# Will this change to a Trainium2 kernel pass its check?

The kernel runs 3 model parts in a row (loftr, wavlm, wan) on the 8 cores of one Trainium2 chip. It is written with Tile and Bass and kept as a source tree under src/, which a build step joins into one file. The check builds it, runs it in the instruction-level simulator with the race detector on, and compares the outputs with a reference. The source before the change passes.

## The change

~~~diff
--- a/src/loftr/attention.py
+++ b/src/loftr/attention.py
@@ -1,5 +1,6 @@
 from src.common.exchange import SWAP_COLUMNS
 from src.common.types import ACT, ALU, BF16, PART
+from src.common.warm import NS
 from src.loftr.config import FLOOR, TILES
 from src.loftr.qkv import GROUPS, Qkv, biases
 HEADS = ((0, slice(0, 64)), (1, slice(64, 128)))
@@ -116,6 +117,7 @@
     q.values(2)
     a.divide(0)
     a.values(1)
+    k.warm.fill(2 * NS)
     a.scores(2)
     a.roots(1)
     a.states(2)
--- a/src/loftr/config.py
+++ b/src/loftr/config.py
@@ -12,6 +12,6 @@
 )
 OWN_VECTORS = (("loftr_b_q", 1, 128, own_heads), ("loftr_b_k", 1, 128, own_heads))
 ROW_BIASES = ("b_o", "b_mdown", "b_mup")
-N_ROWS = 4
+N_ROWS = 128
 SHARDS = {}
 
--- a/src/loftr/load.py
+++ b/src/loftr/load.py
@@ -13,6 +13,7 @@
         k.nc.sync.dma_start(out=tile[:], in_=k.ins["loftr_x"][PART * i : PART * i + PART, :])
 def rows(k, batch):
     k.live["loftr.x"] = x = k.sbuf("loftr.x")
+    k.nc.gpsimd.memset(x[:], 0.0)
     for i in range(TILES):
         batch.add(x, x[CHUNK * i : CHUNK * i + CHUNK, :], k.ins["loftr_x"][own_tokens(k.pids[batch.queue], i), :])
 def small(k, batch):
--- a/src/loftr/mlp.py
+++ b/src/loftr/mlp.py
@@ -5,6 +5,7 @@
 from src.common.pipe import copy
 from src.common.transpose import columns_with_gain, rows_to_columns
 from src.common.types import ACT, ALU, BF16
+from src.common.warm import NS
 from src.loftr.config import EPS, N_ROWS, ROW_BIASES, TILES, TOKENS
 CHUNKS = (slice(0, 384), slice(384, 768))
 def row_index(name):
@@ -15,9 +16,10 @@
     t["loftr.x2_ps"] = banks = [k.psum([TOKENS, 384]) for _ in CHUNKS]
     for ps, at in zip(banks, CHUNKS):
         pick, row = row_bias(k, rows, N_ROWS, row_index("b_o"), at.start, at.stop, TOKENS)
-        started = accumulate(nc, ps[:], [(pick, row), (k.consts.ident[0:TOKENS, 0:TOKENS], x[:, at])], stop=False)
+        started = accumulate(nc, ps[:], [(pick, row), (k.consts.ident[:, 0:TOKENS], x[:, at])], stop=False)
     k.mark("loftr.mix + 1 us", started)
     start_up(k)
+    k.warm.fill(5 * NS)
     raw = k.small("ln80_raw", [TOKENS, 2, nc.vector.BN_STATS_DIM])
     for n, (ps, at) in enumerate(zip(banks, CHUNKS)):
         accumulate(nc, ps[:], [(mix[:, i, :], w[:, i, at]) for i in range(6)], start=False)
--- a/src/loftr/plan.py
+++ b/src/loftr/plan.py
@@ -12,7 +12,7 @@
     Buf("loftr.b_v", (128,), BF16, "start", "loftr.attn"),
     Buf("loftr.causal", (128,), BF16, "start", "loftr.attn"),
     Buf("loftr.x_all", (D,), BF16, "start", "loftr.attn", bufs=TILES),
-    Buf("loftr.x", (D,), BF16, "start", "loftr.out", rows=TOKENS),
+    Buf("loftr.x", (D,), BF16, "start", "loftr.out"),
     Buf("loftr.junk", (D,), BF16, "loftr.qkv", "loftr.qkv"),
     Buf("loftr.hT", (6, TILES * PART), BF16, "loftr.qkv", "loftr.attn"),
     Buf("loftr.e", (256,), F32, "loftr.qkv", "loftr.attn", bufs=4),
--- a/src/schedule.py
+++ b/src/schedule.py
@@ -31,7 +31,7 @@
         batch("tables", "sync", other_tables, wavlm_load.positions), fill(1),
     ),
     "loftr.up": (tables(GELU), mlp.up),
-    "loftr.down": (mlp.down, tables(LOGS), mlp.rows, turn_vectors, wavlm_load.gains, rope.tables),
+    "loftr.down": (mlp.down, tables(LOGS), mlp.rows, turn_vectors, wavlm_load.gains, rope.tables, fill(0.43)),
     "wavlm.qkv": (
         load("wavlm.w_o", "wavlm.w_up", "wavlm.w_down", "wan.w_mod/a", "wan.w_ck"), wavlm_qkv.qkv,
     ),
@@ -47,7 +47,7 @@
     ),
     "wavlm.mlp": (wavlm_mlp.mlp, close, opened("wan.x"), tables(LOGS)),
     "wan.mod": (
-        memory.values, load("wan.w_mod:1/b", "wan.w_v", "wan.w_up|0", "wan.w_up|2"), memory.key_roots, memory.scale_keys,
+        memory.values, load("wan.w_mod:1/b", "wan.w_v", "wan.w_up|0", "wan.w_up|2"), memory.key_roots, memory.scale_keys, fill(0.65),
     ),
     "wan.memory": (),
     "wavlm.reduce": (step(wavlm_mlp.reduce, fold.gain_and_bias),),
@@ -70,16 +70,16 @@
     "wan.rope": (rope.query_scale,),
     "wan.attn": (wan_attention.attend,),
     "wan.gates": (
-        arrived("wan.cv_hbm", "wan.ck_hbm"), load("wan.w_cq|1", "wan.w_cq|3"), memory.fetch, close,
-        load("wan.w_co|0", "wan.w_co|2", "wan.w_co|1", "wan.w_co|3", "wan.w_up|3"),
-        opened("wan.h2"), mod.gate2, step(mod.gain, 4), fill(1),
+        mod.gate2, arrived("wan.cv_hbm", "wan.ck_hbm"), load("wan.w_cq|1", "wan.w_cq|3"), memory.fetch, close,
+        load("wan.w_co|0", "wan.w_co|2", "wan.w_co|1", "wan.w_co|3", "wan.w_up|3", "wan.w_down"),
+        opened("wan.h2"), step(mod.gain, 4), fill(1),
     ),
     "wan.out": (wan_out.out_projection,),
     "wan.queries": (cross.queries,),
     "wan.cross": (cross.cross,),
     "wan.crossout": (wan_out.cross_out,),
     "wan.gather": (
-        wan_out.gather_rows, close, fetched("wan.h2b"), load("wan.w_down"),
+        wan_out.gather_rows, close, fetched("wan.h2b"),
         opened("wan.parts"), mlp.send_output, enter.send_output, tables(GELU),
         mod.gate5, wan_mlp.bias_rows, fill(2.2),
     ),
--- a/src/wan/load.py
+++ b/src/wan/load.py
@@ -7,8 +7,8 @@
     Load("wan.w_mod:1/b", share=(768, 3072), gate="wavlm.parts + 3 us"), Load("wan.w_v", own=256), Load("wan.w_up|0"), Load("wan.w_up|2"),
     Load("wan.w_o|0", gate="wan.xT"), Load("wan.w_o|1", piece=768),
     Load("wan.w_o|2", gate="wan.stat_q_all"), Load("wan.w_o|3"), Load("wan.w_cq|0"), Load("wan.w_cq|2", piece=768), Load("wan.w_up|1"),
-    Load("wan.w_cq|1", gate="wan.mix_all"), Load("wan.w_cq|3"), *(Load(f"wan.w_co|{q}") for q in (0, 2, 1, 3)),
-    Load("wan.w_up|3"), Load("wan.w_down", rows=HTILE),
+    Load("wan.w_cq|1", gate="wan.mix + 1 us"), Load("wan.w_cq|3"), *(Load(f"wan.w_co|{q}") for q in (0, 2, 1, 3)),
+    Load("wan.w_up|3"), Load("wan.w_down", rows=HTILE, piece=384),
 ]
 def small(k, batch):
     nc, ins, t = k.nc, k.ins, k.live
--- a/src/wan/mod.py
+++ b/src/wan/mod.py
@@ -44,7 +44,9 @@
                 for part in (high, low):
                     lhs = part[:, f : f + 1].to_broadcast([128, TOKENS])
                     k.nc.tensor.matmul(ps[p, n, :], lhs, k.consts.ident, start=part is high, stop=part is low)
-        k.nc.vector.tensor_copy(gate[:, 384 * c : 384 * c + 384], ps[:].rearrange("p n c -> p (n c)"))
+        one = k.nc.vector.tensor_copy(gate[:, 384 * c : 384 * c + 384], ps[:].rearrange("p n c -> p (n c)"))
+        if c == 0:
+            k.mark("wan.mix + 1 us", one)
 def gate5(k):
     high, low = _two_parts(k, 5)
     k.live["wan.gate5"] = gate = k.sbuf("wan.gate5")
--- a/src/wan/plan.py
+++ b/src/wan/plan.py
@@ -16,7 +16,7 @@
     *quarters("cq", D, *[("wan.qk", "wan.queries"), ("wan.gates", "wan.queries")] * 2),
     *quarters("co", D, *[("wan.gates", "wan.crossout")] * 4),
     *quarters("up", HIDDEN, *[(first, "wan.up") for first in ("wan.mod", "wan.qk", "wan.mod", "wan.gates")]),
-    Buf("wan.w_down", (HTILES, D), BF16, "wan.gather", "wan.down"),
+    Buf("wan.w_down", (HTILES, D), BF16, "wan.gates", "wan.down"),
 ]
 EARLY = [
     Buf("wan.rows", (D,), BF16, "start", "wan.reduce"),
--- a/src/wavlm/attention.py
+++ b/src/wavlm/attention.py
@@ -28,6 +28,7 @@
         for head in range(2):
             for key in range(2):
                 k.nc.tensor.transpose(turned[:, head, key, :], p[:, head, key * 128 : (key + 1) * 128], k.consts.ident)
+        k.warm.fill(2 * NS if u == 3 else 0)
     def copy(self, u):
         b, i = divmod(u, 2)
         if i == 0:
--- a/src/wavlm/load.py
+++ b/src/wavlm/load.py
@@ -3,6 +3,7 @@
 from src.common.halves import HALVES
 from src.common.linear import row_pick
 from src.common.stream import Load
+from src.common.types import PART
 from src.wavlm.config import HALF, ROW_BIASES, ROW_GAINS, TOKENS
 LOADS = [Load(f"wavlm.w_{name}", own=128) for name in "qkv"] + [Load("wavlm.w_o", gate="loftr.y"), Load("wavlm.w_up"), Load("wavlm.w_down")]
 def small(k, batch):
@@ -13,6 +14,7 @@
         batch.add(rows, rows[i : i + 1, :], ins["wavlm_" + name].rearrange("(o c) -> o c", o=1))
     batch.add(rows, rows[2:3, 0:128], ins["wavlm_b_v"].rearrange("(o c) -> o c", o=1)[:, own_heads(k.pids[batch.queue], 128)])
     t["wavlm.gain_rows"] = gains = k.sbuf("wavlm.gain_rows")
+    nc.gpsimd.memset(gains[:], 0.0)
     for i, name in enumerate(ROW_GAINS):
         batch.add(gains, gains[i : i + 1, :], ins["wavlm_" + name].rearrange("(o c) -> o c", o=1))
     t["wavlm.kp"] = kp = k.sbuf("wavlm.kp")
@@ -23,7 +25,7 @@
         ps = k.psum([128, HALF])
         for h, p in HALVES:
             row = k.live["wavlm.gain_rows"][:, HALF * h : HALF * (h + 1)]
-            k.nc.tensor.matmul(ps[p, :], row_pick(k, len(ROW_GAINS), i, TOKENS), row, start=True, stop=True)
+            k.nc.tensor.matmul(ps[p, :], row_pick(k, PART, i, TOKENS), row, start=True, stop=True)
         k.nc.scalar.copy(gains[:, i, :], ps[:])
 def positions(k, batch):
     k.live["wavlm.pos"] = pos = k.sbuf("wavlm.pos")
--- a/src/wavlm/plan.py
+++ b/src/wavlm/plan.py
@@ -9,7 +9,7 @@
     Buf("wavlm.w_up", (6, HIDDEN), BF16, "wavlm.qkv", "wavlm.mlp"),
     Buf("wavlm.w_down", (3, D), BF16, "wavlm.qkv", "wavlm.mlp"),
     Buf("wavlm.rows", (D,), BF16, "start", "wavlm.reduce"),
-    Buf("wavlm.gain_rows", (D,), BF16, "start", "loftr.down", rows=4),
+    Buf("wavlm.gain_rows", (D,), BF16, "start", "loftr.down"),
     Buf("wavlm.gains", (4, HALF), BF16, "loftr.down", "wavlm.end"),
     Buf("wavlm.pos", (2, 2, 256), BF16, "start", "wavlm.attn"),
     Buf("wavlm.hT", (8, 6 * TOKENS), BF16, "loftr.qkv", "wavlm.qkv"),
~~~

## Review

The diff moves wan.w_down to an earlier place in the step wan.gates, gates the load of wan.w_cq|1 on a mark "wan.mix + 1 us", and moves mod.gate2 ahead of arrived. Which lines of src/ define and use marks, gates, arrived, fetched, opened and close?

~~~text
$ grep -rnE 'def (mark|arrived|fetched|opened|close|load|fill|step|row_pick|row_bias|tables|batch|small|sbuf)\b|\.mark\(|wan\.mix|\+ [0-9.]+ us|N_ROWS' src
src/wan/config.py:20:N_ROWS = 6
src/wan/mlp.py:6:from src.wan.config import D, HALF, HTILE, HTILES, N_ROWS, ROW_BIASES, TOKENS
src/wan/mlp.py:42:        pick = row_pick(k, N_ROWS, row, TOKENS)
src/wan/mlp.py:43:        halves.bias(k, ps, pick, lambda h: rows[0:N_ROWS, HALF * h + 384 * c : HALF * h + 384 * c + 384], stop=True)
src/wan/rope.py:4:def tables(k):
src/wan/plan.py:74:    Buf("wan.mix", (8, 2, TOKENS), BF16, "wan.attn", "wan.queries"),
src/wan/plan.py:75:    Buf("wan.mix_all", (16, TOKENS), BF16, "wavlm.mlp", "wan.out"),
src/wan/plan.py:106:    "wan.x": ("wan.xT", "wan.stat_k_all", "wan.stat_q_all", "wan.mod/b", "wan.cv_hbm", "wan.ck_hbm", "wan.mix_all"),
src/wan/fold.py:32:def row_bias(k):
src/wan/memory.py:6:from src.wan.config import D, EPS, MEMORY, N_ROWS, TILES
src/wan/memory.py:34:    bias = row_bias(k, t["wan.rows"], N_ROWS, 5, 0, 256, 128)
src/wan/memory.py:41:            k.mark("wavlm.parts + 3 us", value)
src/wan/memory.py:58:        after(k.tc, load, k.exchange.sent["wan.mix_all"], "the exchange has the DMA engines to itself")
src/wan/attention.py:10:        self.k, self.mix, self.soft = k, k.sbuf("wan.mix"), Softmax(k, 1, "wan_soft")
src/wan/attention.py:48:    received = k.live["wan.mix_all"][:].rearrange("p (r h) t -> p r (h t)", h=2)
src/wan/attention.py:49:    k.exchange.send("wan.mix_all", SWAP_COLUMNS, a.mix[:].rearrange("p s h t -> p s (h t)"), received)
src/wan/load.py:6:    Load("wan.w_mod:0/b", share=(768, 3072), gate="wavlm.h2 + 3 us"), Load("wan.w_cv", own=256), Load("wan.w_q", own=256),
src/wan/load.py:7:    Load("wan.w_mod:1/b", share=(768, 3072), gate="wavlm.parts + 3 us"), Load("wan.w_v", own=256), Load("wan.w_up|0"), Load("wan.w_up|2"),
src/wan/load.py:10:    Load("wan.w_cq|1", gate="wan.mix_all"), Load("wan.w_cq|3"), *(Load(f"wan.w_co|{q}") for q in (0, 2, 1, 3)),
src/wan/load.py:13:def small(k, batch):
src/wan/out.py:7:from src.wan.config import D, EPS, HALF, N_ROWS, ROW_BIASES, TILES, TOKENS
src/wan/out.py:18:            halves.bias(k, ps, row_pick(k, N_ROWS, self.row, TOKENS), lambda h: rows[0:N_ROWS, self.at(c)[h]])
src/wan/out.py:29:    project, lhs = Project(k, "o"), [(f, t["wan.mix_all"][:, f, :]) for f in range(TILES)]
src/wavlm/load.py:8:def small(k, batch):
src/wavlm/out.py:23:    k.mark("wavlm.h2 + 3 us", halves.two_parts(k, parts[0][:], parts[1][:], x1[:]))
src/common/warm.py:10:    def fill(self, ns):
src/common/arena.py:51:    def sbuf(self, name, rows=None):
src/common/consts.py:17:def tables():
src/common/steps.py:2:def load(*names):
src/common/steps.py:4:def opened(name, stream=None):
src/common/steps.py:6:def fill(us):
src/common/steps.py:8:def tables(set_name):
src/common/steps.py:10:def batch(name, queue, *adders, gate=""):
src/common/steps.py:17:def step(work, *args):
src/common/steps.py:19:def close(k):
src/common/steps.py:21:def arrived(*names):
src/common/steps.py:23:def fetched(*names):
src/common/linear.py:6:def row_pick(k, n_rows, row, tokens):
src/common/linear.py:8:def row_bias(k, rows_tile, n_rows, row, lo, hi, tokens):
src/common/exchange.py:31:    def close(self):
(54 lines in all)
~~~

The result placed sends of wan.mix_all in src/wan/attention.py:49, the round "wan.x" in src/wan/plan.py:106 and close at src/common/exchange.py:31; 54 lines were cut at 40, so the mark helper was not shown. How does the exchange send, close and wait, and what does a wait cover?

~~~text
$ cat -n src/common/exchange.py | sed -n '1,80p'
1	from src.common.types import BF16, CORES
2	GROUP = [list(range(CORES))]
3	class Exchange:
4	    def __init__(self, k, buffers, shared):
5	        self.k, self.buffers, self.shared = k, buffers, shared
6	        self.arrived = {}
7	        self.sent = {}
8	        self.open_name = None
9	    def open(self, name, stream=None):
10	        k = self.k
11	        for b in self.buffers[name]:
12	            k.live[b] = self._in_hbm(b) if b in self.shared else k.sbuf(b)
13	        outs = [self._all(b) for b in self.buffers[name]]
14	        self.open_name, self.block = name, k.tc.collective(replica_groups=GROUP, shared_outs=outs, sems=len(outs), stream=stream)
15	        self.cc = self.block.__enter__()
16	        self.incs = {b: (sem, 0) for b, sem in zip(self.buffers[name], self.cc.sems)}
17	    def _in_hbm(self, name):
18	        return self.k.nc.dram_tensor(name.replace(".", "_"), list(self.shared[name]), BF16, addr_space="Shared")
19	    def _all(self, name):
20	        return self.k.live[name][:, :] if name in self.shared else self.k.live[name][:]
21	    def send(self, buf, form, src, dst=None, **more):
22	        name = self.buffers[self.open_name][buf] if isinstance(buf, int) else buf
23	        dst, (sem, inc) = self.k.live[name][:] if dst is None else dst, self.incs[name]
24	        self.incs[name] = sem, inc + self.cc.remote_dma_broadcast_einops(dst, src, remote_sem=sem, **form, **more)
25	        self.sent[self.open_name] = self.sent[name] = self.cc.last_trigger
26	    def wait(self, *names):
27	        for name in names:
28	            wait = self.cc.wait_inc(*self.incs.pop(name), acquire=[self._all(name)])
29	            self.arrived.setdefault(self.open_name, wait)
30	            self.arrived[name] = wait
31	    def close(self):
32	        self.wait(*self.incs)
33	        self.block.__exit__(None, None, None)
34	        self.open_name = None
35	SLOTS = dict(repeat="R p c -> S p R c")
36	ROWS = dict(repeat="R (j t) c -> S (R j) t c")
37	TILE_MAJOR_ROWS = dict(repeat="R (t j) c -> S (R j) t c")
38	SWAP_COLUMNS = dict(rearrange="R p S c -> S p R c")
39	SWAP_ROWS = dict(rearrange="R (S j) c -> S (R j) c")
40	SWAP_TILE_ROWS = dict(rearrange="R (S j) t c -> S (R j) t c")
41	def gather(k, name, src):
42	    k.exchange.send(name + "_hbm", SLOTS, src, k.live[name + "_hbm"][:, :].rearrange("p (r c) -> p r c", r=CORES))
43	def fetch(k, name):
44	    k.live[name] = tile = k.sbuf(name)
45	    k.nc.sync.dma_start(out=tile[:].rearrange("p r c -> p (r c)"), in_=k.live[name + "_hbm"][:, :])
46	def by_token(rows, tiles):
47	    return rows[:, :].rearrange("(t m) c -> m t c", t=tiles)
48	def store(k, queue, out, rows):
49	    n = out.shape[1] // 2
50	    with k.tc.If(k.pids[queue] == 0):
51	        for at in (slice(0, n), slice(n, 2 * n)):
52	            queue.dma_start(out=out[:, at], in_=rows[:, at])
~~~

The diff edits the steps wan.gates and wan.gather and adds fills in loftr.down and wan.mod. In what order do the steps stand between opened wan.x and the close in wan.gates?

~~~text
$ cat -n src/schedule.py | sed -n '14,93p'
14	SHARED = {**loftr_plan.SHARED, **wavlm_plan.SHARED, **wan_plan.SHARED}
15	ORDERED = {getattr(mybir.EngineType, e) for e in ("SP", "PE", "DVE", "Activation", "Pool")}
16	LOGS, GELU = "natural_log_exp_and_others", "gelu_apprx_tanh_and_others"
17	WORK = {
18	    "start": (
19	        loftr_load.tokens, tables(LOGS), batch("first", "scalar", ident, vectors_of("first"), loftr_load.small),
20	        load("loftr.w_k"), batch("own", "sync", vectors_of("own"), loftr_load.own), load("loftr.w_q", "loftr.w_v", "loftr.w_o"),
21	        batch("rows", "gpsimd", loftr_load.rows), load("loftr.w_mup:0", "loftr.w_mup:1"),
22	        batch("later", "sync", vectors_of("later"), wavlm_load.small, wan_load.small, wan_load.angles),
23	        opened("loftr.mix"), fill(4),
24	    ),
25	    "loftr.qkv": (attention.heads,),
26	    "loftr.attn": (
27	        attention.attend, opened("loftr.y"),
28	    ),
29	    "loftr.out": (
30	        mlp.out_projection, load("loftr.w_mdown:0", "loftr.w_mdown:1", "wavlm.w_q", "wavlm.w_k", "wavlm.w_v"),
31	        batch("tables", "sync", other_tables, wavlm_load.positions), fill(1),
32	    ),
33	    "loftr.up": (tables(GELU), mlp.up),
34	    "loftr.down": (mlp.down, tables(LOGS), mlp.rows, turn_vectors, wavlm_load.gains, rope.tables),
35	    "wavlm.qkv": (
36	        load("wavlm.w_o", "wavlm.w_up", "wavlm.w_down", "wan.w_mod/a", "wan.w_ck"), wavlm_qkv.qkv,
37	    ),
38	    "wavlm.attn": (
39	        wavlm_attention.attend, batch("memory", "sync", wan_load.memory, gate="wavlm.mix_all"), load("wan.w_k"),
40	        opened("wavlm.h2"), wavlm_mlp.fold, fill(0.65),
41	    ),
42	    "wavlm.out": (wavlm_out.out_projection,),
43	    "wavlm.gather": (
44	        wavlm_out.gather_rows, arrived("wavlm.h2T"),
45	        tables(GELU), mod.silu, memory.columns, wavlm_out.residual_rows, load("wan.w_mod:0/b", "wan.w_cv", "wan.w_q"),
46	        memory.keys, step(mod.modulation, "a"), step(mod.send, "a"), memory.key_sums, step(rope.send_stats, "cstat"), make_pairs,
47	    ),
48	    "wavlm.mlp": (wavlm_mlp.mlp, close, opened("wan.x"), tables(LOGS)),
49	    "wan.mod": (
50	        memory.values, load("wan.w_mod:1/b", "wan.w_v", "wan.w_up|0", "wan.w_up|2"), memory.key_roots, memory.scale_keys,
51	    ),
52	    "wan.memory": (),
53	    "wavlm.reduce": (step(wavlm_mlp.reduce, fold.gain_and_bias),),
54	    "wavlm.end": (),
55	    "wan.x": (enter.enter,),
56	    "wan.values": (
57	        step(fold.weights, "k"), step(fold.weights, "q"), load("wan.w_o|0", "wan.w_o|1"), fold.column_biases, step(mod.modulation, "b"),
58	        step(fold.weights, "v"), fold.row_bias,
59	    ),
60	    "wan.qk": (
61	        wan_qkv.rows_copy, step(wan_qkv.project, "k", 0), step(wan_qkv.project, "k", 1), step(wan_qkv.stats, "k"), step(rope.turn, "k", 0),
62	        step(rope.send_stats, "stat_k"), step(memory.send, "cv"), step(memory.send, "ck"), step(mod.send, "b"),
63	        step(wan_qkv.project, "q", 0), step(rope.turn, "k", 1), step(wan_qkv.project, "q", 1), step(wan_qkv.stats, "q"), step(rope.turn, "q", 0),
64	        step(rope.send_stats, "stat_q"), arrived("wan.stat_k_all", "wan.stat_q_all"),
65	        load("wan.w_o|2", "wan.w_o|3", "wan.w_cq|0", "wan.w_cq|2", "wan.w_up|1"), enter.residual,
66	    ),
67	    "wan.v": (
68	        step(rope.turn, "q", 1), rope.key_scale, step(wan_qkv.values, (0, 1, 2)), step(rope.scale_key, 0), step(rope.scale_key, 1),
69	    ),
70	    "wan.rope": (rope.query_scale,),
71	    "wan.attn": (wan_attention.attend,),
72	    "wan.gates": (
73	        arrived("wan.cv_hbm", "wan.ck_hbm"), load("wan.w_cq|1", "wan.w_cq|3"), memory.fetch, close,
74	        load("wan.w_co|0", "wan.w_co|2", "wan.w_co|1", "wan.w_co|3", "wan.w_up|3"),
75	        opened("wan.h2"), mod.gate2, step(mod.gain, 4), fill(1),
76	    ),
77	    "wan.out": (wan_out.out_projection,),
78	    "wan.queries": (cross.queries,),
79	    "wan.cross": (cross.cross,),
80	    "wan.crossout": (wan_out.cross_out,),
81	    "wan.gather": (
82	        wan_out.gather_rows, close, fetched("wan.h2b"), load("wan.w_down"),
83	        opened("wan.parts"), mlp.send_output, enter.send_output, tables(GELU),
84	        mod.gate5, wan_mlp.bias_rows, fill(2.2),
85	    ),
86	    "wan.up": (wan_mlp.up, wan_mlp.residual),
87	    "wan.down": (arrived("loftr.y_all"), arrived("wavlm.y_all"), mlp.output, wavlm_mlp.output, wan_mlp.down),
88	    "wan.reduce": (wan_mlp.reduce,),
89	    "wan.end": (wan_mlp.output,),
90	}
91	def run(tc, ins, outs):
92	    with (
93	        tc.sbuf_pool(name="arena", bufs=1) as pool,
~~~

The first grep was cut at 40 lines before the mark helper. Which classes and helpers lie in src/common/stream.py?

~~~text
$ grep -rnE '^ *def |^class ' src/common/stream.py
9:class Load:
16:class Batch:
17:    def __init__(self, k, queue, name):
19:    def add(self, tile, out, src):
23:    def issue(self, gate=""):
31:class Stream:
32:    def __init__(self, k, loads):
35:    def issue(self, *names):
38:    def _issue(self, load):
~~~

Exchange.wait (lines 26-30) acquires just the named tiles, and close (31-34) waits for every name left. In src/schedule.py:72-75 gate2 stood after close; line 64 waits for stat_k_all and stat_q_all. Hazard one: does gate2 read a tile of round wan.x, such as wan.mod/b, that close alone waited for?

~~~text
$ cat -n src/wan/mod.py | sed -n '1,72p'
1	from src.common.exchange import SLOTS
2	from src.common.halves import HALVES
3	from src.common.pipe import copy
4	from src.common.types import ACT, ALU, BF16, F32
5	from src.wan.config import TILES, TOKENS
6	PARTS = {"a": (3, "wan_b_mod"), "b": (6, "wan_b_mod+")}
7	def silu(k):
8	    nc, cond = k.nc, k.vectors["wan_cond"]
9	    half, k.live["wan.silu"] = k.small("wan_half", [128, TILES]), k.sbuf("wan.silu")
10	    nc.scalar.activation(half[:], cond, ACT.Tanh, scale=0.5)
11	    nc.vector.tensor_scalar(half[:], half[:], 1.0, 0.5, op0=ALU.add, op1=ALU.mult)
12	    nc.vector.tensor_tensor(k.live["wan.silu"][:], half[:], cond, ALU.mult)
13	def modulation(k, part):
14	    nc, t, (tiles, bias) = k.nc, k.live, PARTS[part]
15	    w = [t["wan.w_mod/a"]] if part == "a" else [t[f"wan.w_mod:{n}/b"] for n in range(2)]
16	    x, ps, n = t["wan.silu"], k.psum([128, tiles]), TILES // len(w)
17	    for m in range(tiles):
18	        for i in range(TILES):
19	            nc.tensor.matmul(ps[:, m : m + 1], w[i // n][:, i % n, m * 128 : (m + 1) * 128], x[:, i : i + 1], start=i == 0, stop=i == TILES - 1)
20	    t["wan.mod_own/" + part] = own = k.sbuf("wan.mod_own/" + part)
21	    nc.vector.tensor_tensor(own[:], ps[:], k.vectors[bias], ALU.add)
22	def send(k, part):
23	    all_cores = k.live["wan.mod/" + part][:].rearrange("p (r m) -> p r m", r=8)
24	    k.exchange.send("wan.mod/" + part, SLOTS, k.live["wan.mod_own/" + part][:], all_cores)
25	def vector(k, i):
26	    part, at = ("a", i) if i < 2 else ("b", i - 2)
27	    return k.live["wan.mod/" + part][:, TILES * at : TILES * at + TILES]
28	def gain(k, i):
29	    k.live[f"wan.gain{i}"] = gain = k.scratch.tile([128, TILES], F32, name=f"wan_gain{i}", tag=f"wan_gain{i}", bufs=1)
30	    k.nc.vector.tensor_scalar_add(gain[:], vector(k, i), 1.0)
31	def _two_parts(k, i):
32	    high, low = k.small("wan_high", [128, TILES], BF16), k.small("wan_low", [128, TILES], BF16)
33	    k.nc.vector.tensor_copy(high[:], vector(k, i))
34	    k.nc.vector.tensor_tensor(low[:], vector(k, i), high[:], ALU.subtract)
35	    return high, low
36	def gate2(k):
37	    high, low = _two_parts(k, 2)
38	    k.live["wan.gate2"] = gate = k.sbuf("wan.gate2")
39	    for c in range(2):
40	        ps = k.psum([128, 3, 128])
41	        for n in range(3):
42	            for h, p in HALVES:
43	                f = 6 * h + 3 * c + n
44	                for part in (high, low):
45	                    lhs = part[:, f : f + 1].to_broadcast([128, TOKENS])
46	                    k.nc.tensor.matmul(ps[p, n, :], lhs, k.consts.ident, start=part is high, stop=part is low)
47	        k.nc.vector.tensor_copy(gate[:, 384 * c : 384 * c + 384], ps[:].rearrange("p n c -> p (n c)"))
48	def gate5(k):
49	    high, low = _two_parts(k, 5)
50	    k.live["wan.gate5"] = gate = k.sbuf("wan.gate5")
51	    for c in range(4):
52	        ps = k.psum([128, 3, 128])
53	        for n in range(3):
54	            for part in (high, low):
55	                lhs = part[:, 3 * c + n : 3 * c + n + 1].to_broadcast([128, 128])
56	                k.nc.tensor.matmul(ps[:, n, :], lhs, k.consts.ident, start=part is high, stop=part is low)
57	        copy(k.nc.scalar if c % 2 else k.nc.vector, gate[:, 384 * c : 384 * c + 384], ps[:].rearrange("p n c -> p (n c)"))
~~~

Exchange.wait is the place where a receive tile gains its acquire, and src/schedule.py:64 and :73 name four tiles of round wan.x. Which other lines of src/ wait for a round's tile, or name wan.mod/b?

~~~text
$ grep -rnE 'exchange\.(wait|arrived|close|sent)|arrived\(|wan\.mod/|mod_all|def mark|\.arrived|wait_inc' src
src/wan/mlp.py:77:        k.exchange.wait(f"wan.parts_{tile}")
src/wan/mlp.py:98:    k.exchange.wait("wan.y_01")
src/wan/mlp.py:101:    k.exchange.close()
src/wan/plan.py:32:    Buf("wan.mod/b", (48,), F32, "wavlm.mlp", "wan.reduce"),
src/wan/plan.py:34:    Buf("wan.mod/a", (24,), F32, "wavlm.attn", "wan.reduce"),
src/wan/plan.py:106:    "wan.x": ("wan.xT", "wan.stat_k_all", "wan.stat_q_all", "wan.mod/b", "wan.cv_hbm", "wan.ck_hbm", "wan.mix_all"),
src/wan/mod.py:23:    all_cores = k.live["wan.mod/" + part][:].rearrange("p (r m) -> p r m", r=8)
src/wan/mod.py:24:    k.exchange.send("wan.mod/" + part, SLOTS, k.live["wan.mod_own/" + part][:], all_cores)
src/wan/mod.py:27:    return k.live["wan.mod/" + part][:, TILES * at : TILES * at + TILES]
src/wan/enter.py:19:    k.exchange.wait("wan.xT")
src/wan/memory.py:58:        after(k.tc, load, k.exchange.sent["wan.mix_all"], "the exchange has the DMA engines to itself")
src/wavlm/plan.py:36:EXCHANGES = {"wavlm.h2": ("wavlm.h2T", "wavlm.parts_01", "wavlm.parts_23", "wan.mod/a", "wan.cstat_all")}
src/wavlm/attention.py:54:    k.exchange.close()
src/schedule.py:44:        wavlm_out.gather_rows, arrived("wavlm.h2T"),
src/schedule.py:64:        step(rope.send_stats, "stat_q"), arrived("wan.stat_k_all", "wan.stat_q_all"),
src/schedule.py:73:        arrived("wan.cv_hbm", "wan.ck_hbm"), load("wan.w_cq|1", "wan.w_cq|3"), memory.fetch, close,
src/schedule.py:87:    "wan.down": (arrived("loftr.y_all"), arrived("wavlm.y_all"), mlp.output, wavlm_mlp.output, wan_mlp.down),
src/common/stream.py:30:            after(k.tc, section, k.exchange.sent[gate], "the exchange has the DMA engines to itself")
src/common/stream.py:58:            after(k.tc, section, k.exchange.sent[load.gate], "the exchange has the DMA engines to itself")
src/common/steps.py:20:    k.exchange.close()
src/common/steps.py:21:def arrived(*names):
src/common/steps.py:22:    return lambda k: k.exchange.wait(*names)
src/common/exchange.py:6:        self.arrived = {}
src/common/exchange.py:28:            wait = self.cc.wait_inc(*self.incs.pop(name), acquire=[self._all(name)])
src/common/exchange.py:29:            self.arrived.setdefault(self.open_name, wait)
src/common/exchange.py:30:            self.arrived[name] = wait
src/common/kernel.py:32:    def mark(self, name, instruction):
src/common/kernel.py:33:        self.exchange.sent[name] = instruction
src/loftr/mlp.py:82:    k.exchange.wait("wavlm.hT")
src/loftr/attention.py:127:    k.exchange.close()
~~~

The first grep showed the round wan.x with wan.mod/b in src/wan/plan.py:106 and two mix buffers at :74-75. What are the spans of the tiles near the earlier wan.w_down, and which round tiles lie in SBUF?

~~~text
$ cat -n src/wan/plan.py | sed -n '50,115p'
50	    *(Buf("wan.fold_" + name, (6, 256), F32, "wavlm.reduce", "wan.values") for name in "kqv"),
51	    Buf("wan.fold_b", (8,), F32, "wan.x", "wan.qk"),
52	    Buf("wan.fold_row", (256,), BF16, "wan.mod", "wan.attn"),
53	    Buf("wan.b_v", (256,), BF16, "start", "wan.values"),
54	    Buf("wan.xn", (384,), BF16, "wan.x", "wan.x"),
55	    Buf("wan.x", (3, 128), BF16, "wan.x", "wan.v"),
56	    Buf("wan.xT", (8, 6 * TOKENS), BF16, "wavlm.mlp", "wan.v"),
57	    Buf("wan.xTv", (6, 512), BF16, "wan.qk", "wan.attn"),
58	    Buf("wan.sq", (2, 512), BF16, "wan.qk", "wan.qk", bufs=2),
59	    Buf("wan.qg", (2, 512), BF16, "wan.qk", "wan.v"),
60	    Buf("wan.kg", (2, 512), BF16, "wan.qk", "wan.v"),
61	    Buf("wan.v", (4, 256), BF16, "wan.v", "wan.attn"),
62	    Buf("wan.stat_q", (512,), F32, "wan.qk", "wan.attn"),
63	    Buf("wan.stat_k", (512,), F32, "wan.qk", "wan.attn"),
64	    Buf("wan.stat_q_all", (512,), F32, "wavlm.mlp", "wan.rope"),
65	    Buf("wan.stat_k_all", (512,), F32, "wavlm.mlp", "wan.rope"),
66	    Buf("wan.rk", (512,), F32, "wan.v", "wan.v"),
67	    Buf("wan.rq", (4,), F32, "wan.rope", "wan.attn"),
68	    Buf("wan.t1", (512,), BF16, "wan.qk", "wan.v", bufs=2),
69	    Buf("wan.t2", (512,), BF16, "wan.qk", "wan.v", bufs=2),
70	    Buf("wan.qT", (2, 512), BF16, "wan.qk", "wan.attn"),
71	    Buf("wan.kT", (2, 512), BF16, "wan.qk", "wan.attn"),
72	    Buf("wan.p", (1, 512), BF16, "wan.attn", "wan.attn", bufs=3),
73	    Buf("wan.pT", (4, 512), BF16, "wan.attn", "wan.attn", bufs=2),
74	    Buf("wan.mix", (8, 2, TOKENS), BF16, "wan.attn", "wan.queries"),
75	    Buf("wan.mix_all", (16, TOKENS), BF16, "wavlm.mlp", "wan.out"),
76	]
77	CROSS = [
78	    Buf("wan.res", (HALF,), BF16, "wan.qk", "wan.queries"),
79	    Buf("wan.x2", (HALF,), F32, "wan.out", "wan.crossout"),
80	    Buf("wan.x2b", (HALF,), BF16, "wan.out", "wan.queries"),
81	    Buf("wan.x2T", (2, 3, 128), BF16, "wan.queries", "wan.queries"),
82	    Buf("wan.cq", (HALF,), BF16, "wan.queries", "wan.queries"),
83	    Buf("wan.junk", (384,), F32, "wan.queries", "wan.queries", bufs=2),
84	    Buf("wan.cqT", (2, 3, 128), BF16, "wan.queries", "wan.cross"),
85	    Buf("wan.cp", (1, MEMORY), BF16, "wan.cross", "wan.cross", bufs=3),
86	    Buf("wan.cpT", (2, 128), BF16, "wan.cross", "wan.cross", bufs=2),
87	    Buf("wan.cmix", (2, 3, 128), BF16, "wan.cross", "wan.crossout"),
88	    Buf("wan.x3", (HALF,), F32, "wan.crossout", "wan.up"),
89	    Buf("wan.x3n", (HALF,), BF16, "wan.crossout", "wan.gather"),
90	    Buf("wan.h2t", (3, 2, TOKENS), BF16, "wan.gather", "wan.gather", bufs=2),
91	    Buf("wan.h2", (2, 6 * TOKENS), BF16, "wan.gather", "wan.down"),
92	    Buf("wan.h2a", (8, 6 * TOKENS), BF16, "wan.gates", "wan.up"),
93	    Buf("wan.h2b", (8, 6 * TOKENS), BF16, "wan.gather", "wan.up"),
94	    Buf("wan.hid", (512,), BF16, "wan.up", "wan.down", bufs=HTILES),
95	    *(Buf(f"wan.part_{tile}", (D,), BF16, "wan.down", "wan.end") for tile in range(4)),
96	    *(Buf(f"wan.parts_{tile}", (D,), BF16, "wan.gather", "wan.reduce") for tile in range(4)),
97	    Buf("wan.last", (HALF,), F32, "wan.up", "wan.up"),
98	    Buf("wan.b_down", (HALF,), BF16, "wan.gather", "wan.up"),
99	    Buf("wan.x3_high", (HALF,), BF16, "wan.up", "wan.down"),
100	    Buf("wan.x3_low", (HALF,), BF16, "wan.up", "wan.down"),
101	    Buf("wan.y", (HALF,), BF16, "wan.down", "wan.end", bufs=4),
102	    Buf("wan.y_3", (D,), BF16, "wan.gather", "wan.end"),
103	]
104	BUFS = [*WEIGHTS, *EARLY, *SELF, *CROSS]
105	EXCHANGES = {
106	    "wan.x": ("wan.xT", "wan.stat_k_all", "wan.stat_q_all", "wan.mod/b", "wan.cv_hbm", "wan.ck_hbm", "wan.mix_all"),
107	    "wan.h2": ("wan.h2a", "wan.h2b_hbm"),
108	    "wan.parts": ("loftr.y_all", "wavlm.y_all", *(f"wan.parts_{tile}" for tile in range(4)), "wan.y_01", "wan.y_2", "wan.y_3"),
109	}
110	SHARED = {
111	    "wan.h2b_hbm": (128, 8 * 6 * TOKENS), "wan.ck_hbm": (128, 8 * 512), "wan.cv_hbm": (128, 8 * 512),
112	    "wan.y_01": (256, D), "wan.y_2": (128, D),
113	}
~~~

src/wan/mod.py:33-34 and :27 show that gate2 reads wan.mod/b, and the waits listed name it nowhere, so close at src/schedule.py:73 (src/common/exchange.py:31-34) was its wait. What does the library do with a shared output that is read before its acquire: refuse, order or leave it?

~~~text
$ grep -rnE 'shared_outs|def wait_inc|acquire' lib/concourse
(library or docs, not printed)
~~~

That grep in lib/concourse pointed to custom_comms files, such as mesh.py, and was cut before lib/concourse/tile.py. Where do the tile or bass modules define the block, and which errors concern an unacquired read?

~~~text
$ grep -rnE 'def (collective|wait_inc)\b|un-?acquired|not (been )?acquired|shared_outs.*(wait|read|race|before)|(before|without|until).*(acquire|wait_inc)' lib/concourse
(library or docs, not printed)
~~~

The lib grep above did not show the rule for an unacquired read. What do the pages in docs/ say about shared outputs, acquire and wait_inc?

~~~text
$ grep -rnE 'shared_outs|acquire|wait_inc' docs
(library or docs, not printed)
~~~

The greps pointed to lib/concourse/tile.py:727 and :2266 for wait_inc and collective. What does tile.py say that wait_inc's acquire orders, and what of an access that it does not cover?

~~~text
$ cat -n lib/concourse/tile.py | sed -n '727,800p'
(library or docs, not printed)
~~~

tile.py:739-742 makes later reads of acquired buffers wait; nothing read there gives an earlier read such a wait or refuses it. Hazards: gate2's read of wan.mod/b (open); the new w_down span and full-height tiles' SBUF fit (open); the new load gate (open). Does collective, from tile.py:2266, refuse or order an early read of shared_outs?

~~~text
$ cat -n lib/concourse/tile.py | sed -n '2266,2345p'
(library or docs, not printed)
~~~

Lines 2266-2345 of tile.py showed neither a refusal nor an ordering of an early read of shared_outs. Hazard one fires on the lines read: gate2 reads wan.mod/b before the wait in close. Still open, unread: the SBUF fit of the longer wan.w_down span and the full-height tiles, the load order, the moved gate, and the zeroed rows. Does the check report the race on wan.mod/b?

## Verdict

1. The change puts mod.gate2 first in wan.gates, ahead of arrived and close (src/schedule.py:72-75), and gates wan.w_cq|1 on its copy into wan.gate2 for c == 0.
2. gate2 calls _two_parts(k, 2) (src/wan/mod.py:33-37); vector at :25-27 makes that slots 0 to TILES of wan.mod/b, read by the Vector engine at :33 and :34.
3. The other cores write wan.mod/b through the send at src/wan/mod.py:24, in round wan.x (src/wan/plan.py:106). Each name of the round has its own semaphore (src/common/exchange.py:16).
4. Before the change, close (exchange.py:31-34) waited for the names left, with acquire on wan.mod/b, and gate2 followed. The waits found in round wan.x are for wan.xT (src/wan/enter.py:19), the two stat tiles (schedule.py:64) and cv_hbm and ck_hbm (:73); none names wan.mod/b.
5. Now the read is traced ahead of that acquire. By lib/concourse/tile.py:739-742, once peers' writes to a buffer are acquired by a wait_inc, what this core reads or writes there afterwards waits for the arrivals; nothing read there gives an earlier read such a wait. The stat_q wait acquires other tiles and counts other semaphores, so it likely does not order the remote mod/b writes.
6. Nothing read so far orders those writes before the two reads: the race detector likely reports them. Unwritten data at that point is the lesser risk.
7. Open and unread: SBUF fit of wan.w_down from wan.gates and of the full-height tiles, load order, the new mark, the memsets. They weigh less than step 5.

Forecast: data race.

## The check

~~~text
tile_stack_loftr_wavlm_wan.py: 47 modules, 2119 lines
E   concourse.bass_interp.WorkerRaceCondition: Worker process crashed during simulation: 1 (exit code 1), 2 (exit code 1), 3 (exit code 1), 4 (exit code 1), 5 (exit code 1), 6 (exit code 1), 7 (exit code 1), 8 (exit code 1)
E   Worker 1 raised bass_rust.RaceCondition: Multi-core race on wan_mod_b_1498: prior op issued by core 0, current op issued by core 0 (detected on core 0)
E   READ(wan_mod_b_1498) without proper synchronization with prior op WRITE(wan_mod_b_1498) that updates collective_3_88 to 18, but this READ only waited on collective_3_88 >= 16.
E   Prior Instruction I-1866 :  PL RemoteDMABroadcastHostgenTriggerAnt wait:S[DMAHOSTGEN0_88]>=64 out=[dt.float32@wan_mod_b_1498_set:[[48, 128], [1, 48]]] in=[dt.float32@wan_mod_own_b_1803_set:[[6, 128], [1, 6]]] contiguous_bytes=24 remote_sem=124 remote_sem_name=collective_3_88 local_sem_update=SyncUpdate(sync_type='semaphore', id=139, ant_name='DMAHOSTGEN0_88', update_mode='sem-add-imm', update_value=16, update_reg=None) src_stride_d=0 src_stride_i=262144 src_stride_j=0 dst_stride_s=24 dst_stride_i=262144 dst_stride_j=0 dim_i=128 dim_j=1 dst_shared=False cce=0 cce_dtype=0 replica_group_size=8 port_peer_only=False  layer=timed_kernel/wan.qk
E   Current Instruction I-2156 : DVE TensorCopy wait:S[DMAHOSTGEN0_88]>=80 out=[dt.bfloat16@wan_high_2154_set:[[12, 128], [1, 12]]] in=[dt.float32@wan_mod_b_1498_set:[[48, 128], [1, 12]]]  update:S[DVE_88]++1 layer=timed_kernel/wan.gates
E   Prior WRITE AP: PhysicalAccessPattern(ap=[[48, 128], [1, 6]], offset=0, dtype=dt.float32, dynamic_ap_info=None, memref='wan_mod_b_1498', memsetref='wan_mod_b_1498_set', shape_register=None, bass_ap=None)
E   Current READ AP: PhysicalAccessPattern(ap=[[48, 128], [1, 12]], offset=0, dtype=dt.float32, dynamic_ap_info=None, memref='wan_mod_b_1498', memsetref='wan_mod_b_1498_set', shape_register=None, bass_ap=None)
E   Shadow view of prior WRITE:1354
E   Shadow view of current READ:1454
E   Prior Instruction Traceback:
E     File "test_sim_stack_loftr_wavlm_wan.py", line 1161, in test_tile_stack_loftr_wavlm_wan
E       _rtest()
E     File "test_sim_stack_loftr_wavlm_wan.py", line 867, in test_tile_stack_loftr_wavlm_wan
E       _ret = tile_stack_loftr_wavlm_wan_kernel(tc, ins, outs)
E     File "src/main.py:8, in tile_stack_loftr_wavlm_wan_kernel
E       schedule__run(tc, ins, outs)
E     File "src/schedule.py:103, in schedule__run
E       work(k)
E     File "src/common/steps.py:18, in <lambda>
E       return lambda k: work(k, *args)
E     File "src/wan/mod.py:24, in wan_mod__send
E       k.exchange.send("wan.mod/" + part, common_exchange__SLOTS, k.live["wan.mod_own/" + part][:], all_cores)
E     File "src/common/exchange.py:24, in send
E       self.incs[name] = sem, inc + self.cc.remote_dma_broadcast_einops(dst, src, remote_sem=sem, **form, **more)
E     File "concourse/tile.py", line 989, in remote_dma_broadcast_einops
E     File "concourse/bass.py", line 830, in remote_dma_broadcast_einops
E   Current Instruction Traceback:
E     File "test_sim_stack_loftr_wavlm_wan.py", line 1161, in test_tile_stack_loftr_wavlm_wan
E       _rtest()
E     File "test_sim_stack_loftr_wavlm_wan.py", line 867, in test_tile_stack_loftr_wavlm_wan
E       _ret = tile_stack_loftr_wavlm_wan_kernel(tc, ins, outs)
E     File "src/main.py:8, in tile_stack_loftr_wavlm_wan_kernel
E       schedule__run(tc, ins, outs)
E     File "src/schedule.py:103, in schedule__run
E       work(k)
E     File "src/wan/mod.py:37, in wan_mod__gate2
E       high, low = wan_mod___two_parts(k, 2)
E     File "src/wan/mod.py:33, in wan_mod___two_parts
E       k.nc.vector.tensor_copy(high[:], wan_mod__vector(k, i))
E   caused by RuntimeError: in instruction I-2156: OpDebugInfo(OpDebugInfoData { op_name: None, tensorizer_id: None, filename: Some("tile_stack_loftr_wavlm_wan.py"), lineno: Some(1187), bass_funcname: Some("wan_mod___two_parts"), kernel_name: Some("test_tile_stack_loftr_wavlm_wan:timed_kernel/wan.gates"), 
E   (The other workers' errors are in this exception's `raised`, and on stderr.)
1 failed
~~~

## Finding the cause

The check reported the race: I-2156, the TensorCopy at src/wan/mod.py:33, reads wan.mod/b with collective_3_88 waited to 16, while the write of I-1866 brings it to 18. The load order, moved gate and longer spans are still unread; the build did get as far as a run. Does an arrived on wan.mod/b ahead of gate2 let the check go through?

The message names a READ of wan_mod_b_1498 by the DVE TensorCopy I-2156 (src/wan/mod.py:33, from gate2 at :37) that nothing orders after the WRITE of I-1866, the broadcast sent at src/wan/mod.py:24. That write brings collective_3_88 to 18, while the read has waited for 16. The increments of the wan.mod/b send are announced by Exchange.wait (src/common/exchange.py:28), and for this tile that was reached through close (:31-32). The change moved mod.gate2 to the front of wan.gates, ahead of close, so its reads were traced before the wait that acquires the tile. wait_inc makes this core's later accesses of the acquired buffers wait (lib/concourse/tile.py:739-742), so an earlier one gets no wait for these arrivals.

~~~diff
--- a/src/schedule.py
+++ b/src/schedule.py
@@ -70,7 +70,7 @@
     "wan.rope": (rope.query_scale,),
     "wan.attn": (wan_attention.attend,),
     "wan.gates": (
-        mod.gate2, arrived("wan.cv_hbm", "wan.ck_hbm"), load("wan.w_cq|1", "wan.w_cq|3"), memory.fetch, close,
+        arrived("wan.mod/b"), mod.gate2, arrived("wan.cv_hbm", "wan.ck_hbm"), load("wan.w_cq|1", "wan.w_cq|3"), memory.fetch, close,
         load("wan.w_co|0", "wan.w_co|2", "wan.w_co|1", "wan.w_co|3", "wan.w_up|3", "wan.w_down"),
         opened("wan.h2"), step(mod.gain, 4), fill(1),
     ),
~~~

The two reads of wan.mod/b in gate2 get a wait for the arrivals, the race should go, and close no longer waits for that tile because wait has popped it. The early gate2 and the mark for the load stay. The check likely passes; a second fault in the other hunks is the open risk.

~~~text
tile_stack_loftr_wavlm_wan.py: 47 modules, 2119 lines
Relative error of output 0 in the simulator: 3.004e-03
Relative error of output 1 in the simulator: 8.234e-03
Relative error of output 2 in the simulator: 7.903e-03
1 passed
~~~

## Why

In src/schedule.py the change put mod.gate2 at the front of wan.gates, ahead of close. gate2 reads wan.mod/b through _two_parts (src/wan/mod.py:33-34), and the wait that acquires this tile was reached through close (src/common/exchange.py:31-32). The check reported a RaceCondition: the TensorCopy of line 33 had waited for collective_3_88 at 16, while the broadcast sent at src/wan/mod.py:24 brings it to 18. With arrived("wan.mod/b") added directly before gate2, and the other hunks kept, the check passed, which ties the failure to the read standing ahead of that wait.

In these runs, gate2 raced on wan.mod/b where it was traced ahead of the wait that acquires the tile, and passed where it followed that wait, whether the wait came through close or through its own arrived.

Read before the verdict: src/common/exchange.py:1-80, src/schedule.py:14-93, src/wan/mod.py:1-72, src/wan/plan.py:50-115, lib/concourse/tile.py:727-800, lib/concourse/tile.py:2266-2345.
